# Will this change to a Trainium2 kernel pass its check?

The kernel runs 4 model parts in a row (deberta, fastc, griffin, zamba) on the 8 cores of one Trainium2 chip. It is written with Tile and Bass and kept as a source tree under src/, which a build step joins into one file. The check builds it, runs it in the instruction-level simulator with the race detector on, and compares the outputs with a reference. The source before the change passes.

## The change

~~~diff
--- a/src/common/consts.py
+++ b/src/common/consts.py
@@ -41,6 +41,8 @@
     def core(self):
         core = self.nc.inline_tensor(core_table(), name="core_c")
         return self.table[:], core[bass.ds(self.pid, 1), :].partition_broadcast(P)
+    def turned(self):
+        self.nc.gpsimd.tensor_copy(self.anti[:], self.anti32[:])
     def picks(self):
         dve = self.nc.vector
         for first, count in ((0, 5), (5, 2)):
--- a/src/common/stream.py
+++ b/src/common/stream.py
@@ -25,6 +25,8 @@
         load(g, n, g.loads[n], calm)
 def free(g, n, reader):
     reader.then_inc(g.ring.freed[n % TURNS], 1)
+def sent(g, source):
+    g.nc.sync.clobber_nop([g.nc.sync.lower_ap(source)])
 def arrived(g, first):
     first.then_inc(g.ring.calm, 1)
 def load(g, n, pieces, calm):
--- a/src/deberta/load.py
+++ b/src/deberta/load.py
@@ -1,23 +1,24 @@
 import concourse.bass as bass
 from src.common import stream, window
 from src.common.arena import BF16, P, WEIGHTS, recut
+from src.common.window import ROWS
 from src.deberta.config import E, FC, KC
 from src.deberta.plan import B_A, B_DOWN, B_O, B_UP, G_A, W_DOWN, W_O, W_QKV, W_UP
 RAW = 3 * E * KC
 def first(g):
-    d, small, act = g.deberta, g.sem.small, g.nc.scalar
+    d, act = g.deberta, g.nc.scalar
     d.w_qkv = [g.arena.put(f"raw_{c}", [P, RAW], BF16, WEIGHTS[0] + n * RAW * 2) for n, c in enumerate("qkv")]
     def x(i):
         view = g.ins["deberta_x"][i * 2 * P : (i + 1) * 2 * P, :].rearrange("(i p) f -> p i f", p=P)
-        stream.bring(g, f"de_x{i}", small[4 + i], act, [((d.x0, d.x1, d.x2)[i][:], view)])
-    def w(n, sem):
-        stream.bring(g, f"de_w{n}", sem, act, [(d.w_qkv[n][:], stream.rows_inner(g.ins["deberta_w_" + "qkv"[n]]))])
+        stream.bring(g, f"de_x{i}", g.sem.small[4 + i], act, [((d.x0, d.x1, d.x2)[i][:], view)])
     x(0)
     x(1)
-    w(0, small[2])
+    weights(g, 0, g.nc.sync)
     x(2)
-    w(1, small[3])
-    w(2, g.ring.landed[W_QKV])
+    weights(g, 1, act)
+def weights(g, n, queue):
+    out, sem = g.deberta.w_qkv[n], (g.sem.small[2], g.sem.small[3], g.ring.landed[W_QKV])[n]
+    stream.bring(g, f"de_w{n}", sem, queue, [(out[:], stream.rows_inner(g.ins["deberta_w_" + "qkv"[n]]))])
 def run(g):
     nc, ins, d = g.nc, g.ins, g.deberta
     w = lambda n: ins["deberta_" + n]
@@ -25,22 +26,19 @@
     rows = [(d.rows[i : i + 1, at : at + E], w("b_" + n)[bass.ds(first, E)].unsqueeze(0)) for i, n in enumerate("qkv") for at, first in ((0, odd * P), (E, E))]
     rows += [(d.rows[at : at + k, :], w(n)[:].rearrange("(k p) -> k p", p=P)) for at, n, k in ((G_A, "g_a", KC), (B_A, "b_a", KC), (B_UP, "b_up", FC))]
     stream.bring(g, "de_rows", g.sem.small[0], nc.sync, rows)
-    stream.bring(g, "de_far", g.sem.small[1], nc.sync, [(d.far_a[:], hankel(g, d.far_a, odd * 2, 0)), (d.far_b[:], hankel(g, d.far_b, 1, 384 - 384 * odd))])
-    nc.gpsimd.memset(d.flat[:], 0.0)
-    items = [g.c.core()]
+    stream.bring(g, "de_far", g.sem.small[1], nc.sync, [(d.far_a[:], hankel(g, d.far_a, odd * 2, 0))])
+    weights(g, 2, nc.sync)
+    for t in (d.ka[E:P, :], d.kb[0:E, :], d.mixt[:], d.flat[:]):
+        nc.gpsimd.memset(t, 0.0)
+    items = [(d.far_b[:], hankel(g, d.far_b, 1, 384 - 384 * odd)), g.c.core()]
     items += [(d.xr[at : at + n, :], w("x")[bass.ds(first, n), :]) for first, n, at in window.pieces(g.c.pid)]
     items += [(d.flat[lane : lane + 1, :], w(n)[:].unsqueeze(0)) for n, lane in (("b_o", B_O), ("b_down", B_DOWN))]
     stream.bring(g, "de_small", g.sem.small[7], nc.sync, items)
-    stream.feed(g, W_O, W_UP + 1)
-def clear(g):
-    d = g.deberta
-    for t in (d.ka[E:P, :], d.kb[0:E, :], d.mixt[:]):
-        g.nc.gpsimd.memset(t, 0.0)
-    g.nc.gpsimd.tensor_copy(g.c.anti[:], g.c.anti32[:])
+    stream.feed(g, W_O, W_UP + 2)
 def late(g):
     d = g.deberta
-    stream.feed(g, W_UP + 2, W_UP + 2, 1)
-    items = [(d.wide[:, i, :], g.ins["deberta_" + n][:].unsqueeze(0).partition_broadcast(P)) for i, n in enumerate(("g_a", "b_a", "g_m", "b_m"))]
+    stream.sent(g, d.mixt[:])
+    items = [(d.wide[0:ROWS, i, :], g.ins["deberta_" + n][:].unsqueeze(0).partition_broadcast(ROWS)) for i, n in enumerate(("g_a", "b_a", "g_m", "b_m"))]
     stream.bring(g, "de_wide", g.sem.small[4], g.nc.sync, items)
 def hankel(g, out, row, first):
     far = g.ins["deberta_pos_bias"]
--- a/src/deberta/project.py
+++ b/src/deberta/project.py
@@ -32,15 +32,15 @@
         for i in range(4):
             turn_x(g, i, turned, laid_a, laid_d)
         project(g, 0, Q, (packed, 2), laid_a, laid_d, projected)
+        vectors.turn(g, d.rows, d.cols, COLS, 6, (turned, 5), listed)
         turn_x(g, 4, turned, laid_a, laid_d)
         pack(g, nc.vector, K, packed_d)
         turn_x(g, 5, turned, laid_a, laid_d)
         project(g, 0, K, (packed_d, 2), laid_a, laid_d, projected)
+        finish(g, 0, listed, projected, queried, keyed)
         project(g, 1, Q, (packed, 2), laid_a, laid_d, projected)
-        vectors.turn(g, d.rows, d.cols, COLS, 6, (turned, 7), listed)
         project(g, 1, K, (packed_d, 2), laid_a, laid_d, projected)
-        for j in range(2):
-            finish(g, j, listed, projected, queried, keyed)
+        finish(g, 1, listed, projected, queried, keyed)
         nc.vector.wait_ge(queried, 2)
         nc.vector.tensor_copy(d.qb[:], d.qt[:, bass.ds(g.c.pid_of[nc.vector] % 2 * 384, 384)]).then_inc(queried, 1)
 def pack(g, engine, n, packed):
@@ -57,7 +57,7 @@
     for k in range(KC):
         last = nc.tensor.transpose(bank[:, k, :], (d.x0, d.x1, d.x2)[i // 2][:, i % 2, :].rearrange("p (f k) -> p k f", k=KC)[:, k, :], g.c.eye[:])
     last.then_inc(turned, 1)
-    engine.wait_ge(turned, i + 1)
+    engine.wait_ge(turned, i + 1 + (i >= 4))
     copy(d.xt[:, :, i * P : (i + 1) * P], bank).then_inc(laid, 1)
 def project(g, j, n, packed, laid_a, laid_d, projected):
     pe, d = g.nc.tensor, g.deberta
--- a/src/schedule.py
+++ b/src/schedule.py
@@ -37,7 +37,7 @@
     zamba(g)
 def deberta(g):
     de_project.run(g)
-    de_load.clear(g)
+    g.c.turned()
     fc_load.run(g)
     with Exchange(g.tc, de_sends.heads_outs(g)) as x:
         de_attend.run(g)
@@ -46,9 +46,9 @@
     fc_load.clear(g)
     gr_load.clear(g)
     tables.fetch(g, ACT.Gelu_apprx_tanh)
+    de_load.late(g)
+    stream.feed(g, 5, 11)
     de_mix.run(g)
-    de_load.late(g)
-    stream.feed(g, 5, 11, 1)
     fc_load.prepare(g)
     de_ffn.run(g)
     stream.feed(g, 12, 14)
~~~

## Review

The change moves weight loads, memsets, the rows turn and the late feed. This first look asks how src/common/stream.py orders ring loads, semaphores and the calm argument that the change drops from stream.feed.

~~~text
$ cat -n src/common/stream.py | sed -n '1,80p'
1	from types import SimpleNamespace
2	from src.common.arena import BF16, P, WEIGHTS, recut
3	UNIT = 2048
4	TURNS = 8
5	PLACES = (
6	    (0, 2, ()), (2, 3, ()), (5, 3, ()), (8, 3, ()), (11, 3, ()), (14, 3, ()),
7	    (17, 3, ()), (20, 3, ()), (23, 2, ()), (25, 2, ()), (0, 2, (0,)), (2, 2, (1,)),
8	    (4, 3, (1, 2)), (7, 3, (2, 3)), (10, 1, (3,)), (11, 2, (4,)), (13, 2, (4, 5)), (15, 2, (5,)),
9	    (17, 2, (6,)), (19, 3, (6, 7)), (22, 3, (7, 8)), (0, 3, (10, 11)), (3, 3, (11, 12)), (6, 2, (12, 13)),
10	    (8, 3, (13, 14)), (11, 3, (15, 16)), (14, 3, (16, 17)), (17, 2, (18,)), (19, 2, (19,)), (21, 2, (19, 20)),
11	    (23, 4, (9, 20)), (0, 4, (21, 22)), (4, 2, (22,)), (6, 2, (23,)),
12	)
13	def ring(nc, tc, arena):
14	    put = lambda n, first, units: arena.put(f"load{n}", [P, units * UNIT], BF16, WEIGHTS[0] + first * UNIT * 2)
15	    return SimpleNamespace(
16	        slots=[put(n, first, units) for n, (first, units, _) in enumerate(PLACES)],
17	        landed=[tc.alloc_semaphore(f"landed{i}") for i in range(TURNS)],
18	        freed=[tc.alloc_semaphore(f"freed{i}") for i in range(TURNS)],
19	        calm=tc.alloc_semaphore("calm"),
20	    )
21	def slot(g, n):
22	    return g.ring.slots[n]
23	def feed(g, first, last, calm=0):
24	    for n in range(first, last + 1):
25	        load(g, n, g.loads[n], calm)
26	def free(g, n, reader):
27	    reader.then_inc(g.ring.freed[n % TURNS], 1)
28	def arrived(g, first):
29	    first.then_inc(g.ring.calm, 1)
30	def load(g, n, pieces, calm):
31	    sp, tensor = g.nc.sync, slot(g, n)
32	    landed = g.ring.landed[n % TURNS]
33	    with g.tc.tile_critical(name=f"load{n}", done={(landed, 16 * len(pieces)): [tensor[:]]}):
34	        if calm:
35	            sp.wait_ge(g.ring.calm, calm)
36	        for m in PLACES[n][2]:
37	            sp.wait_ge(g.ring.freed[m % TURNS], m // TURNS + 1)
38	        for first, view, *rest in pieces:
39	            lane, step = rest or (0, view.shape[-1])
40	            out = tensor[lane : lane + view.shape[0], first : first + 1]
41	            runs = [[step, view.shape[1]]] if len(view.shape) == 3 else []
42	            sp.dma_start(out=recut(out, [out.ap[0], *runs, [1, view.shape[-1]]]), in_=view).then_inc(landed, 16)
43	def rows(w, lo, hi):
44	    return w[lo * P : hi * P, :].rearrange("(k p) n -> p k n", p=P)
45	def cols(w, at, n):
46	    return w[:, at : at + n].rearrange("(k p) n -> p k n", p=P)
47	def rows_inner(w):
48	    return w[:, :].rearrange("(p k) n -> p k n", p=P)
49	def bring(g, name, sem, queue, items):
50	    done = {(sem, 16 * len(items)): list({out.tensor.name: g.arena.whole(out) for out, _ in items}.values())}
51	    with g.tc.tile_critical(name=name, done=done):
52	        for out, view in items:
53	            queue.dma_start(out=out, in_=view).then_inc(sem, 16)
~~~

Lines 33-42 of stream.py show that a load waits on calm only when calm is nonzero, then on freed counts, and done names landed with 16 per piece. They gave the load body but not the program order. This look asks in what order src/schedule.py issues loads, clears and compute.

~~~text
$ cat -n src/schedule.py | sed -n '1,80p'
1	from concourse import mybir
2	from src.common import stream, tables
3	from src.common.arena import BF16, WORK
4	from src.common.consts import Consts
5	from src.common.exchange import Exchange
6	from src.common.window import OWN
7	from src.deberta import attend as de_attend, ffn as de_ffn, load as de_load, mix as de_mix, plan as de_plan, project as de_project, sends as de_sends
8	from src.fastc import attend as fc_attend, close as fc_close, conv as fc_conv, half as fc_half, load as fc_load, plan as fc_plan, project as fc_project, sends as fc_sends
9	from src.griffin import enter as gr_enter, load as gr_load, mlp as gr_mlp, plan as gr_plan, recur as gr_recur, rows as gr_rows, sends as gr_sends
10	from src.zamba import close as za_close, enter as za_enter, load as za_load, mix as za_mix, plan as za_plan, sends as za_sends
11	ACT = mybir.ActivationFunctionType
12	def place(g):
13	    g.loads = de_plan.loads(g.ins) | fc_plan.loads(g.ins) | gr_plan.loads(g.ins)
14	    shift = lambda plan, by: {n: (at + by, *rest) for n, (at, *rest) in plan.items()}
15	    fc_at = max(de_plan.END, za_plan.END)
16	    gr_at = fc_at + fc_plan.END
17	    work = gr_at + gr_plan.END
18	    lay = lambda name, consts, at, plan: g.arena.lay(name, shift(consts, at) | shift(plan, work), WORK)
19	    g.deberta = lay("de", de_plan.CONSTS, 0, de_plan.WORK)
20	    g.fastc = lay("fc", fc_plan.CONSTS, fc_at, fc_plan.WORK)
21	    g.griffin = lay("gr", gr_plan.CONSTS, gr_at, gr_plan.WORK)
22	    g.zamba = lay("za", za_plan.CONSTS, 0, za_plan.WORK)
23	    dram = lambda name, shape: g.nc.dram_tensor(name, shape, BF16)
24	    g.y_all = [dram("y0_all", [8, OWN, 768]), dram("y1_all", [8, OWN, 512]), dram("y2_all", [512, 8, 128])]
25	def run(g):
26	    place(g)
27	    g.c = Consts(g.nc, g.arena)
28	    g.c.index()
29	    de_load.first(g)
30	    g.c.made()
31	    g.loads |= za_plan.loads(g.ins, g.c.pid)
32	    de_load.slots(g)
33	    de_load.run(g)
34	    deberta(g)
35	    fastc(g)
36	    griffin(g)
37	    zamba(g)
38	def deberta(g):
39	    de_project.run(g)
40	    de_load.clear(g)
41	    fc_load.run(g)
42	    with Exchange(g.tc, de_sends.heads_outs(g)) as x:
43	        de_attend.run(g)
44	        de_sends.heads(g, x)
45	    g.c.picks()
46	    fc_load.clear(g)
47	    gr_load.clear(g)
48	    tables.fetch(g, ACT.Gelu_apprx_tanh)
49	    de_mix.run(g)
50	    de_load.late(g)
51	    stream.feed(g, 5, 11, 1)
52	    fc_load.prepare(g)
53	    de_ffn.run(g)
54	    stream.feed(g, 12, 14)
55	    gr_load.run(g)
56	    tables.fetch(g, ACT.Silu)
57	def fastc(g):
58	    fc_half.run(g, 1)
59	    tables.fetch(g, ACT.Exp)
60	    za_load.run(g)
61	    with Exchange(g.tc, fc_sends.keys_outs(g) + de_sends.rows_outs(g)) as x:
62	        fc_project.keys(g)
63	        fc_sends.keys(g, x)
64	        de_sends.rows(g, x, 2)
65	    fc_project.queries(g)
66	    fc_attend.run(g)
67	    stream.feed(g, 15, 18, 2)
68	    fc_load.late(g)
69	    stream.feed(g, 19, 22, 2)
70	    tables.fetch(g, ACT.Sigmoid)
71	    fc_conv.run(g)
72	    stream.feed(g, 23, 24)
73	    fc_half.run(g, 2)
74	    stream.feed(g, 25, 27)
75	def griffin(g):
76	    gr_load.prepare(g)
77	    tables.fetch(g, ACT.Gelu_apprx_tanh)
78	    with Exchange(g.tc, gr_sends.u_outs(g) + fc_sends.rows_outs(g)) as x:
79	        fc_close.run(g)
80	        gr_enter.scale(g)
~~~

The stream.py lines do not show the projection. This look asks what counts turned, listed, projected and queried carry in src/deberta/project.py.

~~~text
$ cat -n src/deberta/project.py | sed -n '1,80p'
1	import concourse.bass as bass
2	from concourse import mybir
3	from src.common import clock, vectors
4	from src.common.arena import BF16, P
5	from src.deberta.config import D, E, KC
6	from src.deberta.plan import B_K, B_Q, COLS
7	Q, K, V = range(3)
8	ACT, ALU = mybir.ActivationFunctionType, mybir.AluOpType
9	def run(g):
10	    nc, d, arena = g.nc, g.deberta, g.arena
11	    turned, projected = g.sem.pe[:2]
12	    laid_a, keyed = g.sem.act[:2]
13	    laid_d, queried, listed, packed_d = g.sem.dve[:4]
14	    packed = g.sem.pool[0]
15	    done = {
16	        (turned, 7): [d.x0[:], d.x1[:], d.x2[:], d.rows[:], g.c.eye[:]],
17	        (laid_a, 3): [d.xt[:], *arena.held(4)],
18	        (laid_d, 3): [d.xt[:], *arena.held(5)],
19	        (packed, 4): [d.w[:], d.w_qkv[Q][:], d.w_qkv[V][:]],
20	        (packed_d, 2): [d.w[:], d.w_qkv[K][:]],
21	        (projected, 4): [d.xt[:], d.w[:], g.c.ones[:]],
22	        (listed, 1): [d.cols[:], *arena.held(6)],
23	        (queried, 2): [d.qt[:], d.cols[:], *arena.held(0, 2)],
24	        (queried, 3): [d.qb[:]],
25	        (keyed, 3): [d.ka[:], *arena.held(1)],
26	        (keyed, 4): [d.kb[:], d.cols[:], *arena.held(3)],
27	    }
28	    with g.tc.tile_critical(name="de_project", done=done):
29	        pack(g, nc.gpsimd, Q, packed)
30	        pack(g, nc.gpsimd, V, packed)
31	        clock.keep(g, 0, 6)
32	        for i in range(4):
33	            turn_x(g, i, turned, laid_a, laid_d)
34	        project(g, 0, Q, (packed, 2), laid_a, laid_d, projected)
35	        turn_x(g, 4, turned, laid_a, laid_d)
36	        pack(g, nc.vector, K, packed_d)
37	        turn_x(g, 5, turned, laid_a, laid_d)
38	        project(g, 0, K, (packed_d, 2), laid_a, laid_d, projected)
39	        project(g, 1, Q, (packed, 2), laid_a, laid_d, projected)
40	        vectors.turn(g, d.rows, d.cols, COLS, 6, (turned, 7), listed)
41	        project(g, 1, K, (packed_d, 2), laid_a, laid_d, projected)
42	        for j in range(2):
43	            finish(g, j, listed, projected, queried, keyed)
44	        nc.vector.wait_ge(queried, 2)
45	        nc.vector.tensor_copy(d.qb[:], d.qt[:, bass.ds(g.c.pid_of[nc.vector] % 2 * 384, 384)]).then_inc(queried, 1)
46	def pack(g, engine, n, packed):
47	    d = g.deberta
48	    w = d.w_qkv[n][:].rearrange("p (k m) -> p k m", k=KC)
49	    engine.tensor_copy(d.w[:, n, :, 0:E], w[:, :, bass.ds(g.c.pid_of[engine] % 2 * P, E)]).then_inc(packed, 1)
50	    engine.tensor_copy(d.w[:, n, :, E:P], w[:, :, E:P]).then_inc(packed, 1)
51	def turn_x(g, i, turned, laid_a, laid_d):
52	    nc, d = g.nc, g.deberta
53	    bank = g.arena.bank(4 + i % 2, BF16)[:, 0:D].rearrange("p (k t) -> p k t", k=KC)
54	    laid, engine, copy = (laid_d, nc.vector, nc.vector.tensor_copy) if i % 2 else (laid_a, nc.scalar, nc.scalar.copy)
55	    if i >= 2:
56	        nc.tensor.wait_ge(laid, i // 2)
57	    for k in range(KC):
58	        last = nc.tensor.transpose(bank[:, k, :], (d.x0, d.x1, d.x2)[i // 2][:, i % 2, :].rearrange("p (f k) -> p k f", k=KC)[:, k, :], g.c.eye[:])
59	    last.then_inc(turned, 1)
60	    engine.wait_ge(turned, i + 1)
61	    copy(d.xt[:, :, i * P : (i + 1) * P], bank).then_inc(laid, 1)
62	def project(g, j, n, packed, laid_a, laid_d, projected):
63	    pe, d = g.nc.tensor, g.deberta
64	    pe.wait_ge(laid_a, 2 + j)
65	    pe.wait_ge(laid_d, 1 + 2 * j)
66	    pe.wait_ge(*packed)
67	    for k in range(KC):
68	        last = pe.matmul(g.arena.bank(2 * j + n)[:, 0:384], lhsT=d.w[:, n, k, :], rhs=d.xt[:, k, j * 384 : j * 384 + 384], start=k == 0, stop=k == KC - 1)
69	    last.then_inc(projected, 1)
70	def finish(g, j, listed, projected, queried, keyed):
71	    nc, d, half = g.nc, g.deberta, slice(j * 384, j * 384 + 384)
72	    for engine in (nc.vector, nc.scalar):
73	        engine.wait_ge(listed, 1)
74	    nc.vector.wait_ge(projected, 2 * j + 1)
75	    nc.vector.tensor_scalar(d.qt[:, half], g.arena.bank(2 * j)[:, 0:384], d.cols[:, B_Q : B_Q + 1], 0.125, ALU.add, ALU.mult).then_inc(queried, 1)
76	    nc.scalar.wait_ge(projected, 2 * j + 2)
77	    for k, lanes in ((d.ka, slice(0, E)), (d.kb, slice(E, P))):
78	        nc.scalar.activation(k[lanes, half], g.arena.bank(2 * j + 1)[lanes, 0:384], ACT.Identity, bias=d.cols[lanes, B_K : B_K + 1]).then_inc(keyed, 1)
~~~

The project lines keep projected at 2j+1 and 2j+2 and turned reaches five for the rows and six and seven for x tiles 4 and 5. Open hazards: shared bytes of d.wide, d.mixt, d.ka and d.kb; lost calm wait; reused small[4]; landed[0]. This look asks where src/deberta/plan.py places these tiles.

~~~text
$ cat -n src/deberta/plan.py | sed -n '1,80p'
1	from src.common.arena import BF16, F32, P
2	from src.common.stream import cols, rows
3	from src.common.window import LEFT, RIGHT, ROWS
4	from src.deberta.config import D, E, FC, KC, T
5	B_O, B_DOWN = 0, 1
6	B_Q, B_K, B_V, G_A, B_A, B_UP = 0, 1, 2, 3, 9, 15
7	COLS = 39
8	W_QKV, W_O, W_UP, W_DOWN = 0, 1, 2, 5
9	CONSTS = {
10	    "rows": (0, [40, P], BF16),
11	    "cols": (256, [P, 40], F32),
12	    "far_a": (416, [P, 1408], BF16),
13	    "far_b": (3232, [P, 1024], BF16),
14	    "flat": (5280, [P, D], BF16),
15	    "wide": (6816, [P, 4, D], BF16),
16	    "xr": (12960, [ROWS, D], BF16),
17	}
18	END = 14496
19	WORK = {
20	    "x0": (0, [P, 2, D], BF16),
21	    "x1": (3072, [P, 2, D], BF16),
22	    "x2": (6144, [P, 2, D], BF16),
23	    "pt": (0, [P, 2, 6, 384], BF16),
24	    "xt": (9216, [P, KC, T], BF16),
25	    "hid": (9216, [P, FC, ROWS], BF16),
26	    "hi": (14400, [ROWS, D], BF16),
27	    "lo": (15936, [ROWS, D], BF16),
28	    "w": (18432, [P, 3, KC, P], BF16),
29	    "res": (18432, [ROWS, D], F32),
30	    "qt": (23040, [P, T], BF16),
31	    "qb": (24576, [P, 384], BF16),
32	    "cen": (23040, [ROWS, D], BF16),
33	    "ka": (25344, [P, T], BF16),
34	    "x1t": (25344, [P, KC, ROWS], BF16),
35	    "v": (26880, [P, 6, P], BF16),
36	    "y": (26880, [ROWS, D], BF16),
37	    "p": (37088, [P, 3, T], BF16),
38	    "diag": (31488, [P, 2, P], BF16),
39	    "stat": (32000, [P, 9, 4], F32),
40	    "mixt": (32160, [P, LEFT + T + RIGHT], BF16),
41	    "mixr": (33728, [P, 8, ROWS], BF16),
42	    "bn": (35456, [ROWS, 2, 6], F32),
43	    "mv": (35520, [ROWS, 4], F32),
44	    "kb": (35552, [P, T], BF16),
45	}
46	def loads(ins):
47	    w = lambda n: ins["deberta_w_" + n]
48	    out = {}
49	    heads = w("o")[:, :].rearrange("(i h e) n -> e i h n", i=4, h=3)
50	    out[W_O] = [(j * D, heads[:, :, h, :], lane, 2 * D) for j in range(2) for h, lane in ((2 * j, 0), (1, E))]
51	    for i in range(3):
52	        out[W_UP + i] = [(0, cols(w("up"), 1024 * i, 1024))]
53	        out[W_DOWN + i] = [(0, rows(w("down"), 8 * i, 8 * i + 8))]
54	    return out
~~~

The plan gives W_UP 2, so load 4 loses calm, and mixt starts at byte 32160, with mixr next at 33728. Those lines do not show how memory is shared. This look asks how src/common/arena.py places tiles.

~~~text
$ cat -n src/common/arena.py | sed -n '1,80p'
1	from types import SimpleNamespace
2	from concourse import bass, mybir
3	BF16 = mybir.dt.bfloat16
4	F32 = mybir.dt.float32
5	SIZE = {BF16: 2, F32: 4}
6	P = 128
7	CONSTS = (16512, 16512 + 5632)
8	WEIGHTS = (CONSTS[1], CONSTS[1] + 9 * 12288)
9	WORK = (WEIGHTS[1], 229344)
10	class Arena:
11	    def __init__(self, nc):
12	        self.nc, self.at, self.placed = nc, {}, {}
13	        self.slab = nc.alloc_sbuf_tensor("slab", [P, (WORK[1] - CONSTS[0]) // 4], F32)
14	        self.pairs = [nc.alloc_psum_tensor(f"pair{i}", [P, 1024], F32) for i in range(2)]
15	        self.singles = [nc.alloc_psum_tensor(f"bank{i}", [P, 512], F32) for i in range(4, 8)]
16	    def place(self, region, name, shape, dtype=BF16):
17	        at = self.at.setdefault(region, region[0])
18	        self.at[region] = at + -(-nbytes(shape, dtype) // 32) * 32
19	        assert self.at[region] <= region[1], f"{name}: region ends at {region[1]}, needs {self.at[region]}"
20	        return self.put(name, shape, dtype, at)
21	    def put(self, name, shape, dtype, at):
22	        tensor = self.nc.alloc_sbuf_tensor_at(name, list(shape), dtype, offset=at)
23	        self.placed[tensor.name] = tensor
24	        return tensor
25	    def lay(self, layer, plan, region):
26	        out = SimpleNamespace()
27	        for name, (at, shape, dtype) in plan.items():
28	            assert at % 32 == 0 and region[0] + at + nbytes(shape, dtype) <= region[1], f"{layer} {name}: {at} + {nbytes(shape, dtype)}"
29	            setattr(out, name, self.put(f"{layer}_{name}", shape, dtype, region[0] + at))
30	        return out
31	    def bank(self, i, dtype=F32):
32	        ap = self.pairs[i // 2][:, i % 2 * 512 : i % 2 * 512 + 512] if i < 4 else self.singles[i - 4][:]
33	        return ap if dtype == F32 else ap.bitcast(dtype)
34	    def pair(self, i, width):
35	        return self.pairs[i][:].rearrange("p (b n) -> p b n", b=2)[:, :, 0:width]
36	    def whole(self, ap):
37	        return self.placed[ap.tensor.name][:]
38	    def held(self, *banks):
39	        return [self.pairs[b // 2][:] if b < 4 else self.singles[b - 4][:] for b in banks]
40	def nbytes(shape, dtype):
41	    size = SIZE[dtype]
42	    for n in shape[1:]:
43	        size *= n
44	    return size
45	def recut(view, steps):
46	    return bass.AP(view.tensor, view.offset, steps)
~~~

The schedule puts de_load.late after de_mix.run in the old code and before it in the changed code. This look asks what de_mix.run waits on, reads and increments.

~~~text
$ cat -n src/deberta/mix.py | sed -n '1,80p'
1	from src.common import clock, norms, stream
2	from src.common.window import ROWS
3	from src.deberta.config import D, EPS, KC
4	from src.deberta.plan import B_A, B_O, G_A, W_O
5	LEFT, RIGHT = slice(0, 512), slice(512, 768)
6	def sums(g):
7	    return g.arena.bank(0)[0:ROWS, :], g.arena.bank(1)[0:ROWS, 0:256]
8	def run(g):
9	    nc, d, arena = g.nc, g.deberta, g.arena
10	    summed, s = g.sem.pe[0], g.sem.norm
11	    left, right = sums(g)
12	    done = {
13	        (summed, 2): [d.mixr[:], d.w_o[:], d.flat[:], d.xr[:], g.c.pick[:]],
14	        (s.tallied, 4): [d.bn[:]],
15	        (s.rooted, 1): [g.c.root[:]],
16	        (s.shifted, 1): [d.mv[:]],
17	        (s.centred_d, 1): arena.held(0),
18	        (s.centred_a, 1): arena.held(0),
19	        (s.flipped, 2): [d.cen[:], g.c.eye[:], g.c.ones[:], *arena.held(6)],
20	        (s.fed_d, 4): [d.x1t[:], d.cols[:], *arena.held(4)],
21	        (s.fed_a, 2): [d.x1t[:], *arena.held(5)],
22	    }
23	    with g.tc.tile_critical(name="de_mix", done=done):
24	        add_up(g, (left, right), summed)
25	        norms.moments(g, 0, ((left, (summed, 1)), (right, (summed, 2))), d.bn, d.mv, EPS)
26	        norms.centre(g, 0, (("dve", left, d.cen[:, LEFT]), ("act", right, d.cen[:, RIGHT])), d.mv)
27	        clock.keep(g, 6, 7)
28	        parts = ((range(0, 4), 4, (s.centred_d, 1), "dve"), (range(4, 6), 5, (s.centred_a, 1), "act"))
29	        norms.flip(g, 0, d.cen[:], parts, d.x1t, d.cols[:, G_A : G_A + KC], d.cols[:, B_A : B_A + KC])
30	def add_up(g, outs, summed):
31	    pe, d = g.nc.tensor, g.deberta
32	    for out, cols in zip(outs, (LEFT, RIGHT)):
33	        pe.matmul(out, lhsT=g.c.eye[0:ROWS, 0:ROWS], rhs=d.xr[:, cols], start=True, stop=False)
34	    bias = lambda out, cols: pe.matmul(out, lhsT=g.c.pick[:, B_O, 0:ROWS], rhs=d.flat[:, cols], start=False, stop=cols is RIGHT)
35	    bias(outs[0], LEFT)
36	    clock.keep(g, 6, 24)
37	    for out, cols in zip(outs, (LEFT, RIGHT)):
38	        for r in range(8):
39	            last = pe.matmul(out, lhsT=d.mixr[:, r, :], rhs=d.w_o[:, r * D + cols.start : r * D + cols.stop], start=False, stop=cols is LEFT and r == 7)
40	            if cols is LEFT and r == 0:
41	                stream.arrived(g, last)
42	        if cols is LEFT:
43	            last.then_inc(summed, 1)
44	    stream.free(g, W_O, last)
45	    bias(outs[1], RIGHT).then_inc(summed, 1)
~~~

Load 11 waits for freed[1], which mix.py line 44 increments and which now follows it in program order. This look asks which pages in docs speak of queue order, semaphore races and critical sections.

~~~text
$ grep -rnE 'critical|clobber|race|same queue|FIFO|in order' docs
(library or docs, not printed)
~~~

The docs grep pointed to programming-models/02-tile.md through docs/SKILL.md line 168. This look asks where lines on critical sections and the done argument lie in it.

~~~text
$ grep -rnE 'tile_critical|Critical sections' docs/trainium-docs/programming-models/02-tile.md
(library or docs, not printed)
~~~

The grep pointed to Critical sections in programming-models/02-tile.md, from line 116 on. This look asks how increments of a listed semaphore are ordered between sections and what a section with done waits for.

~~~text
$ cat -n docs/trainium-docs/programming-models/02-tile.md | sed -n '108,181p'
(library or docs, not printed)
~~~

The lines of 02-tile.md, 135 to 166, show that with done= an increment of a listed semaphore waits for the count of the section before, and that alloc_sbuf_tensor_at placements under different names on shared bytes are aliases, whose accesses Tile orders, outside section bodies and at their edges, as if they overlapped in a single tensor. Load 11 takes units 2 to 4 and load 1 takes 2 to 5, so they share bytes. This look asks which lines issue work on sync, increment calm or freed, or set a manual schedule.

~~~text
$ grep -rnE 'nc\.sync|\.sync\.|tile_critical\(|gpsimd\.(memset|dma)|manual_schedule|arrived\(|stream\.free' src
src/main.py:25:    with tc.manual_schedule(engines={order.SP, order.Activation, order.DVE, order.Pool}):
src/griffin/recur.py:27:    with g.tc.tile_critical(name="gr_recur", done=done):
src/griffin/recur.py:46:                    stream.free(g, W_U + k, last)
src/griffin/recur.py:48:                    stream.arrived(g, last)
src/griffin/mlp.py:16:    with g.tc.tile_critical(name=f"gr_wide{h}", done=done):
src/griffin/mlp.py:37:    with g.tc.tile_critical(name=f"gr_narrow{h}", done=done):
src/griffin/mlp.py:46:                    stream.free(g, W_MLP, last)
src/griffin/mlp.py:60:                stream.arrived(g, last)
src/griffin/mlp.py:74:    with g.tc.tile_critical(name=f"gr_sum{h}", done=done):
src/griffin/mlp.py:79:            stream.free(g, W_DOWN, first)
src/griffin/rows.py:9:    g.nc.sync.dma_start(out=g.griffin.x[:], in_=y1[bass.ds(g.c.pid * OWN, OWN), :])
src/griffin/rows.py:32:    with g.tc.tile_critical(name="gr_rows", done=done):
src/griffin/rows.py:57:                    stream.free(g, W_O + k, last)
src/griffin/rows.py:69:            stream.free(g, W_GATE, first)
src/griffin/enter.py:20:    with g.tc.tile_critical(name="gr_scale", done=done):
src/griffin/enter.py:52:    with g.tc.tile_critical(name="gr_in", done=done):
src/griffin/enter.py:70:    with g.tc.tile_critical(name="gr_split", done=done):
src/griffin/load.py:10:        g.nc.gpsimd.memset(t[:], 0.0)
src/griffin/load.py:24:    stream.bring(g, "gr_small", g.sem.small[2], g.nc.sync, items)
src/griffin/load.py:39:    with g.tc.tile_critical(name="gr_prepare", done=done):
src/deberta/mix.py:23:    with g.tc.tile_critical(name="de_mix", done=done):
src/deberta/mix.py:41:                stream.arrived(g, last)
src/deberta/mix.py:44:    stream.free(g, W_O, last)
src/deberta/project.py:28:    with g.tc.tile_critical(name="de_project", done=done):
src/deberta/ffn.py:26:    with g.tc.tile_critical(name="de_ffn", done=done):
src/deberta/attend.py:30:    with g.tc.tile_critical(name="de_attend", done=done):
src/deberta/attend.py:64:                    stream.free(g, W_QKV, last)
src/deberta/load.py:27:    stream.bring(g, "de_rows", g.sem.small[0], nc.sync, rows)
src/deberta/load.py:28:    stream.bring(g, "de_far", g.sem.small[1], nc.sync, [(d.far_a[:], hankel(g, d.far_a, odd * 2, 0)), (d.far_b[:], hankel(g, d.far_b, 1, 384 - 384 * odd))])
src/deberta/load.py:29:    nc.gpsimd.memset(d.flat[:], 0.0)
src/deberta/load.py:33:    stream.bring(g, "de_small", g.sem.small[7], nc.sync, items)
src/deberta/load.py:38:        g.nc.gpsimd.memset(t, 0.0)
src/deberta/load.py:44:    stream.bring(g, "de_wide", g.sem.small[4], g.nc.sync, items)
src/schedule.py:105:    z, sp = g.zamba, g.nc.sync
src/schedule.py:106:    g.nc.gpsimd.memset(z.raw[:, :, 0:3], 0.0)
src/common/stream.py:28:def arrived(g, first):
src/common/stream.py:31:    sp, tensor = g.nc.sync, slot(g, n)
src/common/stream.py:33:    with g.tc.tile_critical(name=f"load{n}", done={(landed, 16 * len(pieces)): [tensor[:]]}):
src/common/stream.py:51:    with g.tc.tile_critical(name=name, done=done):
src/common/consts.py:24:        nc.gpsimd.memset(self.ones[:], 1.0)
(75 lines in all)
~~~

The last grep showed manual_schedule at src/main.py line 25 over SP, Activation, DVE and Pool. This look asks whether traced order of the sync engine is fixed there, since load 11 would now stand ahead of de_mix.

~~~text
$ cat -n src/main.py | sed -n '1,50p'
1	from types import SimpleNamespace
2	from concourse import mybir
3	from src import schedule
4	from src.common import stream
5	from src.common.arena import Arena
6	from src.common.sems import Sems
7	from src.deberta import config as deberta
8	from src.griffin import config as griffin
9	from src.zamba import config as zamba
10	ALL = ("core_a", "core_b", "hbm")
11	PAIR = ("core_a", "core_b")
12	def input_shard_spec():
13	    spec = {}
14	    spec.update(deberta.spec(ALL, PAIR))
15	    spec.update(griffin.spec(ALL, PAIR))
16	    spec.update(zamba.spec(ALL, PAIR))
17	    return spec
18	def tile_stack_deberta_fastc_griffin_zamba_kernel(tc, ins, outs):
19	    nc = tc.nc
20	    arena = Arena(nc)
21	    g = SimpleNamespace(nc=nc, tc=tc, ins=ins, outs=outs, arena=arena)
22	    g.sem = Sems(tc)
23	    g.ring = stream.ring(nc, tc, arena)
24	    order = mybir.EngineType
25	    with tc.manual_schedule(engines={order.SP, order.Activation, order.DVE, order.Pool}):
26	        schedule.run(g)
~~~

The sync order is settled by the main.py lines. This look asks what bank and counts vectors.turn uses, since the change moves it before x tiles 4 and 5.

~~~text
$ cat -n src/common/vectors.py | sed -n '1,40p'
1	from concourse import mybir
2	MULT = mybir.AluOpType.mult
3	def turn(g, rows, cols, count, bank, turned, listed):
4	    sem, value = turned
5	    out = g.arena.bank(bank, rows.dtype)[:, 0:count]
6	    g.nc.tensor.transpose(out, rows[0:count, :], g.c.eye[0:count, 0:count]).then_inc(sem, 1)
7	    g.nc.vector.wait_ge(sem, value)
8	    g.nc.vector.tensor_copy(cols[:, 0:count], out).then_inc(listed, 1)
~~~

The main.py lines showed manual order for SP, and the last lines show the rows turn reaching turned 5 on bank 6. The mix lines show W_O released at mix.py line 44. Load 11 waits for that in de_mix, and de_mix reads bytes that load 11 now writes earlier in traced order. The check is to show whether this wait cycle fires.

## Verdict

1. The change moves feed(5, 11) ahead of de_mix.run, drops calm, and moves late, the memsets, load 0's weights, far_b and the rows turn.
2. Before, load 11 was traced behind de_mix; PLACES gives it units 2 to 4 and a wait on freed[1] >= 1. W_O, load 1, holds units 2 to 5. PE frees W_O at mix.py line 44, inside de_mix.
3. Now SP waits in load 11 for that increment. The slots of loads 1 and 11 are placed with alloc_sbuf_tensor_at under different names on shared bytes, so across the sections Tile orders their accesses as if they overlapped in a single tensor: the w_o matmuls of de_mix, traced later, wait for load 11's landed[3]. Load 11 waits for de_mix and de_mix for load 11: a cycle. This weighs most and comes out as a deadlock, likely found by the build.
4. Load 10 waits for freed[0], attend.py line 64, still traced earlier: safe.
5. Repeated small[4] and landed semaphores are listed in done, and increments wait for the previous section's count: closed.
6. Turned reaches 5 for rows, 6 and 7 for x tiles 4 and 5, and the waits match; projected keeps 2j+1 and 2j+2: closed.
7. The bytes of wide, 6816 to 12960, are apart from the other deberta constants: closed there.
8. In plan.py, ka, kb and mixt share no bytes with x0, xt or w: closed there. The order of the clobber on mixt against the send was not read to the end and stays open.

Forecast: deadlock.

## The check

~~~text
tile_stack_deberta_fastc_griffin_zamba.py: 47 modules, 2436 lines
E   concourse.bass_interp.DeadlockException: Deadlock detected!
Core 0 deadlocked waiting for Sem134 (shifted), sem=0 is_ge 1 in I-6346
Core 0 deadlocked waiting for Sem101 (pe0), sem=9 is_ge 10 in I-1051
Core 0 deadlocked waiting for Sem132 (tallied), sem=0 is_ge 4 in I-1060
Core 0 deadlocked waiting for Sem149 (freed1), sem=0 is_ge 1 in I-1002
Core 0 deadlocked waiting for Sem143 (landed3), sem=16 is_ge 32 in I-6345
(cores stuck: [0, 1, 2, 3, 4, 5, 6, 7]; every core's waits and its program are in check.log)
1 failed
~~~

## Finding the cause

The check deadlocked in the run and thereby showed that the cycle fires: SP waits at freed1 and PE waits at landed3 for 32. The question for this patch is whether tracing load 11 alone behind de_mix clears the deadlock and passes.

The run names freed1 with 0 where 1 is needed in I-1002 and landed3 with 16 where 32 is needed in I-6345. Load 3 has given landed3 its 16. Load 11, whose PLACES entry is (2, 2, (1,)), waits on SP for freed[1] >= 1, and that first increment comes from stream.free(g, W_O, last), mix.py line 44. Its slot shares units 2 to 4 with W_O in load 1, so Tile makes the later traced w_o matmuls of de_mix wait for landed3 at 32. Neither side can go on, and pe0, tallied and shifted are left waiting behind them. The line that set it off is stream.feed(g, 5, 11), moved ahead of de_mix.run in src/schedule.py.

~~~diff
--- a/src/schedule.py
+++ b/src/schedule.py
@@ -47,8 +47,9 @@
     gr_load.clear(g)
     tables.fetch(g, ACT.Gelu_apprx_tanh)
     de_load.late(g)
-    stream.feed(g, 5, 11)
+    stream.feed(g, 5, 10)
     de_mix.run(g)
+    stream.feed(g, 11, 11)
     fc_load.prepare(g)
     de_ffn.run(g)
     stream.feed(g, 12, 14)
~~~

The kernel likely passes. Loads 5 to 10 stay early, since load 10 waits for freed[0] from de_attend. Load 11 is traced after the w_o reads, so the w_o matmuls no longer wait for it and W_O can be freed first.

~~~text
tile_stack_deberta_fastc_griffin_zamba.py: 47 modules, 2437 lines
Relative error of output 0 in the simulator: 3.128e-03
Relative error of output 1 in the simulator: 4.646e-03
Relative error of output 2 in the simulator: 7.251e-03
Relative error of output 3 in the simulator: 8.437e-03
1 passed
~~~

The fix was run again with one part left out at a time (lines of the changed kernel):
- src/schedule.py:50: needed; without it: E   concourse.bass_interp.DeadlockException: Deadlock detected!
- src/schedule.py:52: needed; without it: E   concourse.bass_interp.WorkerFailure: Worker process crashed during simulation: 1 (exit code 1), 2 (exit code 1), 3 (exit code 1), 4 (exit code 1), 5 (exit code 1), 6 (exit code 1), 7 (exit code 1)

## Why

In the changed src/schedule.py, stream.feed(g, 5, 11) stands ahead of de_mix.run. Load 11 then waits on nc.sync for freed[1] >= 1, whose first increment comes from de_mix at src/deberta/mix.py line 44. Its slot shares units 2 to 4 with W_O, so the w_o matmuls, traced later, wait for landed[3] to reach 32. The run stopped with freed1 at 0 and landed3 at 16. Tracing load 11 alone behind de_mix passed, and with only src/schedule.py line 50 of that patch left out the run deadlocked again. In these runs, load 11 traced ahead of the W_O reads whose release it awaited deadlocked, while load 11 traced only behind them passed.

Read before the verdict: src/common/stream.py:1-80, src/schedule.py:1-80, src/deberta/project.py:1-80, src/deberta/plan.py:1-80, src/common/arena.py:1-80, src/deberta/mix.py:1-80, docs/trainium-docs/programming-models/02-tile.md:108-181, src/main.py:1-50, src/common/vectors.py:1-40.
